# Will this change to a Trainium2 kernel pass its check?

The kernel runs 3 model parts in a row (retnet, t5enc, opt) on the 8 cores of one Trainium2 chip. It is written with Tile and Bass and kept as a source tree under src/, which a build step joins into one file. The check builds it, runs it in the instruction-level simulator with the race detector on, and compares the outputs with a reference. The source before the change passes.

## The change

~~~diff
--- a/src/common/consts.py
+++ b/src/common/consts.py
@@ -6,6 +6,8 @@
         nc = env.nc
         self.carve = Carve(env.arena, "const")
         square = lambda: self.carve.tile([P, P], BF16)
+        self.filler = env.arena.sbuf("send", [P, 512], BF16, 12288)
+        nc.vector.memset(self.filler, 1.0)
         self.identity, self.flip, self.mask = square(), square(), square()
         self.mean_model, self.mean_head = square(), square()
         one_where(nc, self.identity, step=-1, base=0)
--- a/src/common/heads.py
+++ b/src/common/heads.py
@@ -1,5 +1,5 @@
 from src.common.columns import Column, columns
-from src.common.kinds import ACT, ALU, BF16, P
+from src.common.kinds import ACT, BF16, P
 HEADS, WIDTH = 4, 64
 PAIRS = HEADS // 2
 class Heads:
@@ -32,8 +32,10 @@
     def query(bank, m):
         for h in (2 * m, 2 * m + 1):
             rows, out = half(h), heads.q[h][half(h), cols]
-            add = 0.0 if bias("q") is None else bias("q")[rows, m : m + 1]
-            nc.vector.tensor_scalar(out, bank[rows, :], add, scale, op0=ALU.add, op1=ALU.mult)
+            if bias("q") is None:
+                nc.scalar.activation(out, bank[rows, :], ACT.Copy, scale=scale)
+            else:
+                nc.scalar.activation(out, bank[rows, :], ACT.Identity, bias=bias("q")[rows, m : m + 1], scale=scale)
     parts = ((w.k, key), (w.v, value), (w.q, query))
     jobs = [Column(panels, m, lambda bank, m=m, f=f: f(bank, m)) for panels, f in parts for m in range(PAIRS)]
     return columns(env, jobs, hidden.natural, hidden.natural_view, chunk, banks, fan, last)
--- a/src/common/mm.py
+++ b/src/common/mm.py
@@ -1,4 +1,4 @@
-from src.common.kinds import ACT, ALU
+from src.common.kinds import ACT, ALU, F32, P
 from src.common.loom import pe_us
 def chain(nc, out, pairs):
     last = len(pairs) - 1
@@ -10,6 +10,10 @@
         nc.tensor.matmul(out, lhsT=weights, rhs=acts, start=i == 0, stop=i == last)
         if i % stride == stride - 1:
             yield pe_us(stride, cols)
+def warm(env, bank, matmuls):
+    out = env.arena.bank(bank, [P, 512], F32)
+    for _ in range(matmuls):
+        env.nc.tensor.matmul(out, lhsT=env.const.identity, rhs=env.const.filler, start=True, stop=True)
 class Evac:
     def __init__(self, nc, pattern="sv"):
         self.nc, self.pattern, self.turn = nc, pattern, 0
--- a/src/common/vectors.py
+++ b/src/common/vectors.py
@@ -1,4 +1,4 @@
-from src.common.kinds import BF16, F32, P
+from src.common.kinds import ALU, BF16, F32, P
 GROUPS = (
     ("retnet_g_a", 1, 16), ("retnet_g_m", 1, 16), ("t5enc_g_a", 1, 16), ("t5enc_g_m", 1, 16),
     (None, 4, 16),
@@ -6,7 +6,8 @@
     ("opt_b_up", 2, 8), ("opt_b_q", 2, 2), ("opt_b_k", 2, 2), ("opt_b_v", 2, 2),
 )
 class Vectors:
-    def __init__(self, env, bank):
+    def __init__(self, env, bank, factors):
+        self.factors = factors
         self.env, self.bank, self.where, row = env, bank, {}, 0
         for name, layers, rows in GROUPS:
             self.where[name] = (row, rows)
@@ -28,6 +29,11 @@
         turned = self.env.arena.bank(self.bank, [P, P], BF16)
         self.env.nc.tensor.transpose(turned, rows_in, self.env.const.identity)
         self.env.nc.vector.tensor_copy(self.cols[:, b * P : (b + 1) * P], turned)
+        for name, factor in self.factors.items():
+            first, rows = self.where[name]
+            if first // P == b:
+                cols = self.cols[:, first : first + 2 * rows]
+                self.env.nc.vector.tensor_scalar(cols, cols, factor, None, op0=ALU.mult)
     def later(self, b):
         rows_in = self.load(b)
         yield 12.0
--- a/src/opt/layer.py
+++ b/src/opt/layer.py
@@ -12,7 +12,8 @@
 class Opt:
     def __init__(self, env, layer, weights, x, bufs):
         self.env, self.layer, self.w, self.x, self.bufs = env, layer, weights, x, bufs
-        self.evac, self.first, self.second = Evac(env.nc), [None, None], [None, None]
+        self.evac, self.first, self.second = Evac(env.nc, "sv"), [None, None], [None, None]
+        self.evac_down = Evac(env.nc, "s")
         self.soft, self.banks = attend.softmax(env, bufs), Banks(env.arena, (0, 1, 2))
     def vec(self, name):
         return self.env.vectors.get(f"opt_{name}", self.layer)
@@ -38,7 +39,7 @@
     def down(self, c):
         self.second[c.index] = b = Boundary(self.env, c, 2)
         acts = [self.bufs.hid[c.index][:, e, :] for e in range(HIDDEN // P)]
-        return partial_sums(self.env, self.w.down, acts, b, self.banks, self.evac, c is CHUNKS[-1])
+        return partial_sums(self.env, self.w.down, acts, b, self.banks, self.evac_down, c is CHUNKS[-1])
     def finish(self, c):
         x, bias = self.x[c.index], self.vec("b_down")
         if self.layer + 1 < LAYERS:
--- a/src/opt/mlp.py
+++ b/src/opt/mlp.py
@@ -1,12 +1,9 @@
 from src.common.columns import Column, columns
-from src.common.kinds import ACT, ALU, P
+from src.common.kinds import ACT, P
 from src.opt.config import HIDDEN
 def up(env, panels, hidden, bias, out, banks, last):
     def relu(bank, m):
-        if m % 2:
-            env.nc.scalar.activation(out[:, m, :], bank, ACT.Relu, bias=bias[:, m : m + 1])
-        else:
-            env.nc.vector.tensor_scalar(out[:, m, :], bank, bias[:, m : m + 1], 0.0, op0=ALU.add, op1=ALU.max)
+        env.nc.scalar.activation(out[:, m, :], bank, ACT.Relu, bias=bias[:, m : m + 1])
     jobs = [Column(panels, m, lambda bank, m=m: relu(bank, m)) for m in range(HIDDEN // P)]
     return columns(env, jobs, hidden.by_owner, hidden.owner_view, hidden.chunk, banks, 3, last)
 
--- a/src/retnet/layer.py
+++ b/src/retnet/layer.py
@@ -14,7 +14,8 @@
 class Retnet:
     def __init__(self, env, weights):
         self.env, self.w, self.bufs = env, weights, Buffers(env)
-        self.evac, self.x = Evac(env.nc), streams(env, CHUNKS)
+        self.evac, self.x = Evac(env.nc, "s"), streams(env, CHUNKS)
+        self.evac_down = Evac(env.nc, "s")
         self.turn, self.tables = Banks(env.arena, (4, 5, 6)), Tables(env, self.bufs)
         self.hidden, self.attention = [None, None], [None, None]
         self.first, self.second = [None, None], [None, None]
@@ -28,7 +29,7 @@
     def scale(self, c, rows):
         ingest.scale(self.env, c, rows)
     def ingest(self, c, rows):
-        self.hidden[c.index] = yield from ingest.normed(self.env, c, rows, self.gain("retnet_g_a"), self.turn, self.evac)
+        self.hidden[c.index] = yield from ingest.normed(self.env, c, rows, self.gain("retnet_g_a"), self.turn, Evac(self.env.nc))
     def project(self, c, part):
         h, banks, last = self.hidden[c.index], self.env.banks, c is CHUNKS[-1]
         if part in ("q", "k"):
@@ -58,7 +59,7 @@
     def down(self, c):
         self.second[c.index] = b = Boundary(self.env, c, 4)
         acts = [self.bufs.hid[c.index][:, e, :] for e in range(VT)]
-        return partial_sums(self.env, self.w.down, acts, b, self.env.banks, self.evac, c is CHUNKS[-1])
+        return partial_sums(self.env, self.w.down, acts, b, self.env.banks, self.evac_down, c is CHUNKS[-1])
     def finish(self, c):
         x, env = self.x[c.index], self.env
         def norms(y):
--- a/src/schedule.py
+++ b/src/schedule.py
@@ -6,12 +6,14 @@
 from src.common.exchange import Exchange
 from src.common.kinds import BF16, CORES, ENGINES, KT, P
 from src.common.loom import Loom, in_turn
+from src.common.mm import warm
 from src.common.outputs import PIECES, PITCH, emit
 from src.common.settle import Turn
 from src.common.stream import Stream
 from src.common.tokens import LONG, SHORT
 from src.common.vectors import Vectors
 from src.opt import plan as opt_plan
+from src.opt.config import SCALE
 from src.opt.layer import Opt
 from src.retnet import plan as retnet_plan
 from src.retnet.layer import Retnet
@@ -36,7 +38,7 @@
     weights = [retnet_plan.Weights(env.ins), t5enc_plan.Weights(env.ins), *(opt_plan.Weights(env.ins, i) for i in range(2))]
     a, b = LONG
     env.const = Consts(env)
-    env.vectors = vectors = Vectors(env, bank=7)
+    env.vectors = vectors = Vectors(env, bank=7, factors={"opt_b_q": SCALE})
     ret = Retnet(env, weights[0])
     env.stream = Stream(env, [x for w in weights for x in w.loads])
     rows = [ret.load_rows(a)]
@@ -45,6 +47,7 @@
     env.stream.pump(1)
     rows.append(ret.load_rows(b))
     env.stream.pump()
+    warm(env, 6, 14)
     ret.scale(a, rows[0])
     vectors.turn(0, gains)
     loom.run(ret.ingest(a, rows[0]))
--- a/src/t5enc/layer.py
+++ b/src/t5enc/layer.py
@@ -14,7 +14,8 @@
 class T5enc:
     def __init__(self, env, weights, x):
         self.env, self.w, self.x, self.bufs = env, weights, x, Buffers(env)
-        self.evac, self.opt_x = Evac(env.nc), [None, None]
+        self.evac, self.opt_x = Evac(env.nc, "sv"), [None, None]
+        self.evac_down = Evac(env.nc, "s")
         self.first, self.second = [None, None], [None, None]
         self.soft = attend.softmax(env, self.bufs)
     def load_bias(self, behind):
@@ -36,7 +37,7 @@
     def down(self, c, banks):
         self.second[c.index] = b = Boundary(self.env, c, 4)
         acts = [self.bufs.hid[c.index][:, e, :] for e in range(HIDDEN // P)]
-        return partial_sums(self.env, self.w.down, acts, b, banks, self.evac, c is CHUNKS[-1])
+        return partial_sums(self.env, self.w.down, acts, b, banks, self.evac_down, c is CHUNKS[-1])
     def finish(self, c):
         return to_layer(self.env, self.second[c.index], self.x[c.index], None, self.opt_norms if c.index == 0 else lambda y: [])
     def opt_norms(self, y):
~~~

## Review

The diff places a new tile self.filler in a region named "send" at offset 12288 with 512 BF16 columns, and warm uses arena bank 6. Which other places in src use the arena's sbuf and bank calls or the name "send"?

~~~text
$ grep -rnE '\.sbuf\(|\.bank\(|"send"|Carve\(|class Arena|class Carve|"const"' src
src/retnet/ingest.py:8:ROWS_AT = (("send", 0), ("act", 18432))
src/retnet/ingest.py:13:        rows.append(env.arena.sbuf(region, [P, MODEL], BF16, at + j * 4096))
src/retnet/ingest.py:18:    stat = arena.sbuf("norm", [P, 4, count], F32, chunk.index * 64)
src/retnet/ingest.py:20:        junk, total = arena.sbuf("norm", [P, MODEL], BF16, 1024 + j % 2 * 4096), stat[:, 0, j : j + 1]
src/retnet/ingest.py:41:    rows = arena.sbuf("norm", [chunk.own, MODEL], BF16, 9216)
src/retnet/ingest.py:46:    turned = arena.bank(bank, [P, KT, chunk.own], BF16)
src/retnet/tables.py:6:        tile = lambda shape, dtype, at: env.arena.sbuf("att", shape, dtype, bufs.temp + at)
src/retnet/project.py:15:    temp = [arena.sbuf("att", [P, chunk.width], F32, bufs.temp + i * 1536) for i in range(4)]
src/retnet/project.py:33:        stat = env.arena.sbuf("att", [P, 2], F32, bufs.temp + 6144 + n * 32)
src/retnet/project.py:34:        wide = env.arena.sbuf("att", [P, VALUE], F32, bufs.temp + 6400 + n % 2 * 2048)
src/retnet/plan.py:14:        act = Carve(env.arena, "act")
src/retnet/plan.py:21:        att = Carve(env.arena, "att")
src/retnet/retention.py:19:            faded = self.env.arena.sbuf("att", [P, chunk.width], BF16, bufs.rows + r * 768)
src/retnet/retention.py:26:        self.square = arena.sbuf("att", [P, VT, chunk.width], BF16, bufs.squares)
src/retnet/retention.py:27:        self.raw = arena.sbuf("send", [P, VT, chunk.width], F32, 0)
src/retnet/retention.py:42:        var = arena.bank(self.stat_bank, [P, chunk.width], F32)
src/retnet/retention.py:44:        safe, scratch, self.scale = (arena.sbuf("send", [P, chunk.width], F32, 6144 + i * 1536) for i in range(3))
src/schedule.py:24:        flat = lambda name: arena.sbuf(name, [P, CORES * KT * 48], BF16)
src/common/norm.py:11:        return self.env.arena.sbuf("norm", shape, dtype, at)
src/common/norm.py:22:        mean = self.env.arena.bank(self.bank, [P, self.own], F32)
src/common/outputs.py:7:    rows = env.arena.sbuf("norm", [own, MODEL], BF16, ROWS)
src/common/outputs.py:10:        turned = env.arena.bank(bank, [own, half, P], BF16)
src/common/arena.py:8:    ("send", 15360),
src/common/arena.py:13:    ("const", 4352),
src/common/arena.py:16:class Arena:
src/common/arena.py:38:class Carve:
src/common/arena.py:42:        t = self.arena.sbuf(self.region, shape, dtype, self.at)
src/common/arena.py:53:        return self.arena.bank(self.indices[(self.turn - 1) % len(self.indices)], shape, dtype)
src/common/stream.py:45:            load.tile = self.env.arena.sbuf("ring", [P, load.k, load.width], BF16, at)
src/common/consts.py:7:        self.carve = Carve(env.arena, "const")
src/common/vectors.py:28:        turned = self.env.arena.bank(self.bank, [P, P], BF16)
src/common/attention.py:23:        return self.env.arena.sbuf("att", shape, dtype, self.at + at)
src/common/attention.py:43:        bank = arena.bank(self.score_banks[turn % len(self.score_banks)], [P, PARTS, 512 if width > 256 else 256], F32)[:, :, :width]
src/common/attention.py:57:        bank = self.env.arena.bank(self.turn_banks[turn % len(self.turn_banks)], [P, n * P], BF16)
src/common/attention.py:66:            self.mixed[unit.tile] = self.env.arena.bank(self.mix_bank, [P, HEADS, WIDTH], F32)
src/common/attention.py:81:        last = self.env.arena.bank(self.last_bank, [P, HEADS * WIDTH // P, P], BF16)
src/common/heads.py:44:        turned = env.arena.bank(turn_bank, [P, PAIRS, P], BF16)
src/common/boundary.py:11:        tile = self.arena.sbuf("send", [P, CORES, per, own], BF16, self.at)
src/common/boundary.py:42:        two = self.env.arena.sbuf("norm", [P, 6, self.size], BF16, 0)
src/common/boundary.py:43:        one = self.env.arena.sbuf("norm", [P, self.size], F32, 12 * self.size)
(46 lines in all)
~~~

The grep listed the users of "send": ingest rows from 0, retention's tiles, and the tile of src/common/boundary.py:11 at self.at; the diff adds the filler at 12288. "send" has 15360 bytes at src/common/arena.py:8. The same file allocates every region. How does Arena place tiles and banks, and does it track live tiles?

~~~text
$ cat -n src/common/arena.py | sed -n '1,60p'
1	from src.common.kinds import P, size_of
2	REGIONS = (
3	    ("ring", 65536),
4	    ("hidden0", 12288),
5	    ("hidden1", 12288),
6	    ("recv0", 12288),
7	    ("recv1", 12288),
8	    ("send", 15360),
9	    ("resid", 6144),
10	    ("norm", 19520),
11	    ("act", 30720),
12	    ("att", 21504),
13	    ("const", 4352),
14	)
15	BANK = 2048
16	class Arena:
17	    def __init__(self, sbuf, psum):
18	        self.pools, self.at, self.count = (sbuf, psum), {}, 0
19	        base = 0
20	        for name, size in REGIONS:
21	            self.at[name] = (base, size)
22	            base += size
23	        self.total = base
24	    def sbuf(self, region, shape, dtype, at=0):
25	        base, size = self.at[region]
26	        need = size_of(dtype)
27	        for n in shape[1:]:
28	            need *= n
29	        assert at + need <= size, (region, shape, at, need, size)
30	        return self._tile(self.pools[0], shape, dtype, base + at)
31	    def bank(self, index, shape, dtype):
32	        return self._tile(self.pools[1], shape, dtype, index * BANK)
33	    def _tile(self, pool, shape, dtype, offset):
34	        assert shape[0] <= P
35	        self.count += 1
36	        name = f"t{self.count}"
37	        return pool.tile(list(shape), dtype, name=name, tag=name, bufs=1, offset=offset)
38	class Carve:
39	    def __init__(self, arena, region, at=0):
40	        self.arena, self.region, self.at = arena, region, at
41	    def tile(self, shape, dtype):
42	        t = self.arena.sbuf(self.region, shape, dtype, self.at)
43	        need = size_of(dtype)
44	        for n in shape[1:]:
45	            need *= n
46	        self.at += -(-need // 32) * 32
47	        return t
48	class Banks:
49	    def __init__(self, arena, indices):
50	        self.arena, self.indices, self.turn = arena, indices, 0
51	    def take(self, shape, dtype):
52	        self.turn += 1
53	        return self.arena.bank(self.indices[(self.turn - 1) % len(self.indices)], shape, dtype)
~~~

The earlier grep placed a flat tile over an arena region at src/schedule.py:24, in the file where the diff adds the warm call and the factors. In what order do Consts, Vectors, the flat tiles and ingest come?

~~~text
$ cat -n src/schedule.py | sed -n '1,75p'
1	from contextlib import ExitStack
2	from src.common.arena import Arena, Banks
3	from src.common.boundary import SendRing
4	from src.common.consts import Consts
5	from src.common.env import Env
6	from src.common.exchange import Exchange
7	from src.common.kinds import BF16, CORES, ENGINES, KT, P
8	from src.common.loom import Loom, in_turn
9	from src.common.outputs import PIECES, PITCH, emit
10	from src.common.settle import Turn
11	from src.common.stream import Stream
12	from src.common.tokens import LONG, SHORT
13	from src.common.vectors import Vectors
14	from src.opt import plan as opt_plan
15	from src.opt.layer import Opt
16	from src.retnet import plan as retnet_plan
17	from src.retnet.layer import Retnet
18	from src.t5enc import plan as t5enc_plan
19	from src.t5enc.layer import T5enc
20	def run(tc, ins, outs):
21	    with ExitStack() as stack:
22	        arena = Arena(stack.enter_context(tc.sbuf_pool(name="arena", bufs=1)), stack.enter_context(tc.psum_pool(name="banks", bufs=1)))
23	        env = Env(tc, ins, outs, arena)
24	        flat = lambda name: arena.sbuf(name, [P, CORES * KT * 48], BF16)
25	        env.hidden, env.recv = [flat(f"hidden{c}") for c in range(2)], [flat(f"recv{c}") for c in range(2)]
26	        chunks = (LONG, LONG, SHORT)
27	        env.landing = [[env.nc.dram_tensor(f"rows{i}_{c.index}", [c.width, PIECES, PITCH], BF16)[:, :, :] for c in chunks[i]] for i in range(3)]
28	        receives = [*env.hidden, *env.recv, *(t for pair in env.landing for t in pair)]
29	        env.exchange = stack.enter_context(Exchange(tc, receives, slots=92))
30	        stack.enter_context(tc.manual_schedule(engines=ENGINES))
31	        env.loom, env.turn, env.sends = Loom(), Turn(), SendRing(arena)
32	        env.banks = Banks(arena, (0, 1, 2, 3))
33	        program(env)
34	def program(env):
35	    loom = env.loom
36	    weights = [retnet_plan.Weights(env.ins), t5enc_plan.Weights(env.ins), *(opt_plan.Weights(env.ins, i) for i in range(2))]
37	    a, b = LONG
38	    env.const = Consts(env)
39	    env.vectors = vectors = Vectors(env, bank=7)
40	    ret = Retnet(env, weights[0])
41	    env.stream = Stream(env, [x for w in weights for x in w.loads])
42	    rows = [ret.load_rows(a)]
43	    gains = vectors.load(0)
44	    ret.tables.load()
45	    env.stream.pump(1)
46	    rows.append(ret.load_rows(b))
47	    env.stream.pump()
48	    ret.scale(a, rows[0])
49	    vectors.turn(0, gains)
50	    loom.run(ret.ingest(a, rows[0]))
51	    ret.tables.rotation(ret.turn)
52	    ret.tables.decay()
53	    ret.scale(b, rows[1])
54	    loom.run(ret.project(a, "q"), ret.project(a, "k"))
55	    loom.braid((ret.project(a, "v"), 24), (ret.ingest(b, rows[1]), 16))
56	    env.pid = env.nc.gpsimd.partition_id()
57	    loom.spawn(ret.own_stream())
58	    loom.run(ret.scores(a), ret.mix(a))
59	    norm = loom.spawn(ret.head_norm(a))
60	    loom.run(ret.project(a, "gate"), ret.project(b, "q"))
61	    loom.join(norm)
62	    ret.finish_mix(a)
63	    loom.run(ret.project(b, "k"), ret.project_out(a))
64	    to_a = loom.spawn(ret.settle(a))
65	    for i in (1, 2):
66	        loom.spawn(vectors.later(i))
67	    loom.run(ret.project(b, "v"), ret.scores(b), ret.mix(b))
68	    norm = loom.spawn(ret.head_norm(b))
69	    loom.run(ret.project(b, "gate"))
70	    loom.join(norm)
71	    ret.finish_mix(b)
72	    loom.run(ret.project_out(b))
73	    to_b = loom.spawn(ret.settle(b))
74	    loom.run(ret.up(a, loom.join(to_a)), ret.down(a))
75	    done_a = loom.spawn(ret.finish(a))
~~~

The arena names tiles at fixed offsets without tracking bytes itself; src/schedule.py:38-54 orders Consts, Vectors, loads, scale, turn and ingest. Open: bytes at send 12288, bank 6, scaled bias columns, and Evac engines. Which columns does opt_b_q occupy, and is the scaled slice inside one block?

~~~text
$ cat -n src/common/vectors.py | sed -n '1,50p'
1	from src.common.kinds import BF16, F32, P
2	GROUPS = (
3	    ("retnet_g_a", 1, 16), ("retnet_g_m", 1, 16), ("t5enc_g_a", 1, 16), ("t5enc_g_m", 1, 16),
4	    (None, 4, 16),
5	    ("opt_g_a", 2, 16), ("opt_b_a", 2, 16), ("opt_g_m", 2, 16), ("opt_b_m", 2, 16), ("opt_b_o", 2, 16), ("opt_b_down", 2, 16),
6	    ("opt_b_up", 2, 8), ("opt_b_q", 2, 2), ("opt_b_k", 2, 2), ("opt_b_v", 2, 2),
7	)
8	class Vectors:
9	    def __init__(self, env, bank):
10	        self.env, self.bank, self.where, row = env, bank, {}, 0
11	        for name, layers, rows in GROUPS:
12	            self.where[name] = (row, rows)
13	            row += layers * rows
14	        self.blocks = -(-row // P)
15	        self.cols = env.const.carve.tile([P, self.blocks * P], F32)
16	    def load(self, b):
17	        nc, env = self.env.nc, self.env
18	        rows_in = env.const.carve.tile([P, P], BF16)
19	        nc.vector.memset(rows_in, 0.0)
20	        for name, layers, rows in GROUPS:
21	            first = self.where[name][0] - b * P
22	            if name and 0 <= first < P:
23	                src = env.ins[name]
24	                src = src.rearrange("l (m p) -> (l m) p", p=P) if layers > 1 else src.rearrange("(m p) -> m p", p=P)
25	                nc.scalar.dma_start(out=rows_in[first : first + layers * rows, :], in_=src)
26	        return rows_in
27	    def turn(self, b, rows_in):
28	        turned = self.env.arena.bank(self.bank, [P, P], BF16)
29	        self.env.nc.tensor.transpose(turned, rows_in, self.env.const.identity)
30	        self.env.nc.vector.tensor_copy(self.cols[:, b * P : (b + 1) * P], turned)
31	    def later(self, b):
32	        rows_in = self.load(b)
33	        yield 12.0
34	        self.turn(b, rows_in)
35	    def get(self, name, layer=0):
36	        first, rows = self.where[name]
37	        return self.cols[:, first + layer * rows : first + (layer + 1) * rows]
~~~

The grep found the rows tiles at src/retnet/ingest.py:8-13 in "send" from byte 0 with a pitch of 4096. How many such tiles are there per chunk, do they reach byte 12288, and how does the ingest use its bank and evac arguments?

~~~text
$ cat -n src/retnet/ingest.py | sed -n '1,60p'
1	from concourse import bass
2	from src.common.hidden import Local
3	from src.common.kinds import ACT, ALU, BF16, CORES, F32, KT, MODEL, P
4	from src.common.loom import pe_us
5	from src.common.rsqrt import rsqrt
6	from src.common.tokens import GRAIN
7	from src.retnet.config import EPS
8	ROWS_AT = (("send", 0), ("act", 18432))
9	def load_rows(env, chunk):
10	    rows = []
11	    for j in range(chunk.tiles):
12	        region, at = ROWS_AT[chunk.index]
13	        rows.append(env.arena.sbuf(region, [P, MODEL], BF16, at + j * 4096))
14	        env.nc.sync.dma_start(out=rows[j], in_=env.ins["retnet_x"][chunk.tile_cols(j), :])
15	    return rows
16	def scale(env, chunk, rows):
17	    nc, arena, count = env.nc, env.arena, chunk.tiles
18	    stat = arena.sbuf("norm", [P, 4, count], F32, chunk.index * 64)
19	    for j, x in enumerate(rows):
20	        junk, total = arena.sbuf("norm", [P, MODEL], BF16, 1024 + j % 2 * 4096), stat[:, 0, j : j + 1]
21	        if j == 1:
22	            nc.vector.scalar_tensor_tensor(junk, x, 1.0, x, op0=ALU.mult, op1=ALU.mult, accum_out=total)
23	        else:
24	            nc.scalar.activation(junk, x, ACT.Square, accum_out=total)
25	    nc.vector.tensor_scalar(stat[:, 1, :], stat[:, 0, :], 1.0 / MODEL, EPS, op0=ALU.mult, op1=ALU.add)
26	    rsqrt(nc, stat[:, 2, :], stat[:, 1, :], stat[:, 3, :])
27	    for j, x in enumerate(rows):
28	        nc.vector.tensor_scalar(x, x, stat[:, 2, j : j + 1], None, op0=ALU.mult)
29	def normed(env, chunk, rows, gain, banks, evac):
30	    nc, count = env.nc, chunk.tiles
31	    out = env.hidden[chunk.index].rearrange("p (k t) -> p k t", k=KT)
32	    for k in range(KT):
33	        turned = banks.take([P, chunk.width], BF16)
34	        for j in range(count):
35	            nc.tensor.transpose(turned[:, j * P : (j + 1) * P], rows[j][:, k * P : (k + 1) * P], env.const.identity)
36	        evac.scaled(out[:, k, :], turned, gain[:, k : k + 1])
37	        yield pe_us(count, P)
38	    return Local(out, chunk)
39	def own_rows(env, chunk, x, bank):
40	    nc, arena, pid = env.nc, env.arena, env.pid
41	    rows = arena.sbuf("norm", [chunk.own, MODEL], BF16, 9216)
42	    for j in range(chunk.tiles):
43	        src = env.ins["retnet_x"][chunk.tile_cols(j), :].rearrange("(r t) f -> r t f", r=CORES)
44	        nc.gpsimd.dma_start(out=rows[j * GRAIN : (j + 1) * GRAIN, :], in_=src[bass.ds(pid, 1), :, :].rearrange("r t f -> (r t) f"))
45	    yield 8.0
46	    turned = arena.bank(bank, [P, KT, chunk.own], BF16)
47	    for k in range(KT):
48	        nc.tensor.transpose(turned[:, k, :], rows[:, k * P : (k + 1) * P], env.const.identity[: chunk.own, : chunk.own])
49	    nc.vector.tensor_copy(x, turned)
~~~

The grep listed src/common/boundary.py:11 as a "send" tile at self.at. Where are LONG and SHORT set, and who are Evac's other users?

~~~text
$ grep -rnE 'LONG =|LONG,|SHORT =|SCALE|scale=|KT =|Evac|evac|class Chunk|def width|def own|PSUM|MODEL =|MODEL, |VT\b.*=|HIDDEN =|ACT =|ENGINES =|"q"' src
src/retnet/config.py:6:HIDDEN = 512
src/retnet/config.py:8:KEY_SCALE = 0.0625
src/retnet/layer.py:3:from src.common.mm import Evac
src/retnet/layer.py:17:        self.evac, self.x = Evac(env.nc), streams(env, CHUNKS)
src/retnet/layer.py:23:    def own_stream(self):
src/retnet/layer.py:31:        self.hidden[c.index] = yield from ingest.normed(self.env, c, rows, self.gain("retnet_g_a"), self.turn, self.evac)
src/retnet/layer.py:34:        if part in ("q", "k"):
src/retnet/layer.py:52:        return partial_sums(self.env, self.w.o, acts, b, self.env.banks, self.evac, c is CHUNKS[-1])
src/retnet/layer.py:61:        return partial_sums(self.env, self.w.down, acts, b, self.env.banks, self.evac, c is CHUNKS[-1])
src/retnet/ingest.py:3:from src.common.kinds import ACT, ALU, BF16, CORES, F32, KT, MODEL, P
src/retnet/ingest.py:25:    nc.vector.tensor_scalar(stat[:, 1, :], stat[:, 0, :], 1.0 / MODEL, EPS, op0=ALU.mult, op1=ALU.add)
src/retnet/ingest.py:29:def normed(env, chunk, rows, gain, banks, evac):
src/retnet/ingest.py:36:        evac.scaled(out[:, k, :], turned, gain[:, k : k + 1])
src/retnet/ingest.py:39:def own_rows(env, chunk, x, bank):
src/retnet/tables.py:2:from src.retnet.config import KEY_SCALE, TOKENS
src/retnet/tables.py:27:        nc.scalar.activation(wide, wide, ACT.Exp, scale=self.rate32)
src/retnet/tables.py:28:        nc.vector.tensor_scalar(wide, wide, KEY_SCALE, None, op0=ALU.mult)
src/retnet/plan.py:5:VT, TILES = VALUE // P, TOKENS // P
src/schedule.py:12:from src.common.tokens import LONG, SHORT
src/schedule.py:26:        chunks = (LONG, LONG, SHORT)
src/schedule.py:54:    loom.run(ret.project(a, "q"), ret.project(a, "k"))
src/schedule.py:60:    loom.run(ret.project(a, "gate"), ret.project(b, "q"))
src/common/mm.py:13:class Evac:
src/common/mm.py:26:            self.nc.scalar.activation(out, in_, ACT.Copy, scale=column)
src/common/tokens.py:3:class Chunk:
src/common/tokens.py:14:LONG = (Chunk(0, 0, 3, 0), Chunk(1, 3, 3, 1))
src/common/tokens.py:15:SHORT = (Chunk(0, 0, 2, 0), Chunk(1, 2, 1, 0, 2 * P * KT))
src/common/tokens.py:16:def owner_order(ap, tiles):
src/common/norm.py:4:SQ, SCALED, OUT, SCALE = 4096, 5632, 8704, 11776
src/common/norm.py:9:        self.wide = self.tile([P, KT, own], F32, SCALED)
src/common/norm.py:26:        v, scratch, out = (self.tile([P, self.own], F32, SCALE + i * 192) for i in range(3))
src/common/outputs.py:1:from src.common.kinds import BF16, CORES, KT, MODEL, P
src/common/project_out.py:4:def partial_sums(env, panels, acts, boundary, banks, evac, last):
src/common/project_out.py:12:            evac.copy(out[:, :, i, :], bank.rearrange("p (s t) -> p s t", s=CORES))
src/common/kinds.py:3:ACT = mybir.ActivationFunctionType
src/common/kinds.py:7:ENGINES = {ENGINE.PE, ENGINE.Activation, ENGINE.DVE, ENGINE.Pool, ENGINE.SP}
src/common/kinds.py:10:MODEL = 2048
src/common/kinds.py:11:KT = MODEL // P
src/common/consts.py:2:from src.common.kinds import ACT, ALU, BF16, MODEL, P
src/common/attention.py:4:from src.common.mm import Evac, chain
(63 lines in all)
~~~

In "send", rows of chunk 0 use the pitch 4096 for chunk.tiles 3 (src/common/tokens.py:14), so 3 times 4096 ends at 12288, where filler begins. opt_b_q starts at row 336 (64+64+6*32+16), inside block 2. How does Boundary place and send tiles that later cover the filler?

~~~text
$ cat -n src/common/boundary.py | sed -n '1,70p'
1	from src.common.kinds import ALU, BF16, CORES, F32, KT, P
2	SEND_BYTES = 15360
3	FLIGHT_US, ADD_US, SLOW_ADD_US = 6.5, 1.6, 3.6
4	class SendRing:
5	    def __init__(self, arena):
6	        self.arena, self.at = arena, 0
7	    def take(self, per, own):
8	        need = CORES * per * own * 2
9	        if self.at + need > SEND_BYTES:
10	            self.at = 0
11	        tile = self.arena.sbuf("send", [P, CORES, per, own], BF16, self.at)
12	        self.at += need
13	        return tile
14	class Boundary:
15	    def __init__(self, env, chunk, groups, slack=False):
16	        self.adder, self.add_us = (env.nc.gpsimd, SLOW_ADD_US) if slack else (env.nc.vector, ADD_US)
17	        self.env, self.chunk, self.groups, self.per = env, chunk, groups, KT // groups
18	        self.size = self.per * chunk.own
19	        whole, step = chunk.buffer(env.recv), CORES * self.size
20	        self.recv = [whole[:, g * step : (g + 1) * step].rearrange("p (r f) -> p r f", r=CORES) for g in range(groups)]
21	        self.slots = [env.exchange.slot() for _ in range(groups)]
22	        self.counts, self.sent = [0] * groups, [None] * groups
23	    def buffer(self):
24	        return self.env.sends.take(self.per, self.chunk.own)
25	    def send(self, g, tile):
26	        self.counts[g] = self.env.exchange.scatter(self.recv[g], tile.rearrange("p s i t -> p s (i t)"), self.slots[g])
27	        self.sent[g] = self.env.loom.clock
28	    def rows(self, g):
29	        return slice(g * self.per, (g + 1) * self.per)
30	    def add_to(self, x, bias, after):
31	        for g in range(self.groups):
32	            while self.sent[g] is None:
33	                yield 0.2
34	            yield max(0.0, self.sent[g] + FLIGHT_US - self.env.loom.clock)
35	            self.add_group(g, x, bias)
36	            if after:
37	                after(self.rows(g))
38	            yield self.add_us
39	    def add_group(self, g, x, bias):
40	        add, own, recv = self.adder.tensor_tensor, self.chunk.own, self.recv[g]
41	        self.env.exchange.arrived(self.slots[g], self.counts[g], recv)
42	        two = self.env.arena.sbuf("norm", [P, 6, self.size], BF16, 0)
43	        one = self.env.arena.sbuf("norm", [P, self.size], F32, 12 * self.size)
44	        add(two[:, 0:4, :], recv[:, 0:4, :], recv[:, 4:8, :], ALU.add)
45	        add(two[:, 4:6, :], two[:, 0:2, :], two[:, 2:4, :], ALU.add)
46	        add(one, two[:, 4, :], two[:, 5, :], ALU.add)
47	        mine = x[:, self.rows(g), :]
48	        add(mine, mine, one.rearrange("p (k t) -> p k t", t=own), ALU.add)
49	        if bias is not None:
50	            cols = bias[:, self.rows(g)].unsqueeze(2).broadcast_to([P, self.per, own])
51	            add(mine, mine, cols, ALU.add)
~~~

Alongside the boundary, the changed Evac patterns decide which engine fills a send tile. The class Evac starts at src/common/mm.py:13. Which engine and which ACT call does each pattern letter select?

~~~text
$ cat -n src/common/mm.py | sed -n '1,45p'
1	from src.common.kinds import ACT, ALU
2	from src.common.loom import pe_us
3	def chain(nc, out, pairs):
4	    last = len(pairs) - 1
5	    for i, (weights, acts) in enumerate(pairs):
6	        nc.tensor.matmul(out, lhsT=weights, rhs=acts, start=i == 0, stop=i == last)
7	def steps(nc, out, pairs, cols, stride=4):
8	    last = len(pairs) - 1
9	    for i, (weights, acts) in enumerate(pairs):
10	        nc.tensor.matmul(out, lhsT=weights, rhs=acts, start=i == 0, stop=i == last)
11	        if i % stride == stride - 1:
12	            yield pe_us(stride, cols)
13	class Evac:
14	    def __init__(self, nc, pattern="sv"):
15	        self.nc, self.pattern, self.turn = nc, pattern, 0
16	    def _scalar_next(self):
17	        self.turn += 1
18	        return self.pattern[(self.turn - 1) % len(self.pattern)] == "s"
19	    def copy(self, out, in_):
20	        if self._scalar_next():
21	            self.nc.scalar.activation(out, in_, ACT.Copy)
22	        else:
23	            self.nc.vector.tensor_copy(out, in_)
24	    def scaled(self, out, in_, column):
25	        if self._scalar_next():
26	            self.nc.scalar.activation(out, in_, ACT.Copy, scale=column)
27	        else:
28	            self.nc.vector.tensor_scalar(out, in_, column, None, op0=ALU.mult)
~~~

The diff imports SCALE from src.opt.config and applies it to the bias, while heads.py applies scale on the bank. Which scale reaches the query closure, and which tiles does it write?

~~~text
$ cat -n src/common/heads.py | sed -n '1,60p'
1	from src.common.columns import Column, columns
2	from src.common.kinds import ACT, ALU, BF16, P
3	HEADS, WIDTH = 4, 64
4	PAIRS = HEADS // 2
5	class Heads:
6	    def __init__(self, env, carve, tokens):
7	        self.q = [carve.tile([P, tokens], BF16) for _ in range(HEADS)]
8	        self.k = [carve.tile([P, tokens], BF16) for _ in range(PAIRS)]
9	        self.v = carve.tile([P, tokens // P, HEADS * WIDTH], BF16)
10	        self.v_flat = [carve.tile([P, 384], BF16) for _ in range(PAIRS)]
11	        self.pending = []
12	        for h, q in enumerate(self.q):
13	            env.nc.gpsimd.memset(q[half(h + 1), :], 0.0)
14	def half(h):
15	    return slice(h % 2 * WIDTH, h % 2 * WIDTH + WIDTH)
16	def project(env, w, hidden, heads, scale, bias, banks, turn_bank, fan, last):
17	    nc, chunk = env.nc, hidden.chunk
18	    cols = chunk.cols
19	    def key(bank, m):
20	        if bias("k") is None:
21	            nc.scalar.activation(heads.k[m][:, cols], bank, ACT.Copy)
22	        else:
23	            nc.scalar.activation(heads.k[m][:, cols], bank, ACT.Identity, bias=bias("k")[:, m : m + 1])
24	    def value(bank, m):
25	        out = heads.v_flat[m][:, : chunk.width]
26	        if bias("v") is None:
27	            nc.scalar.activation(out, bank, ACT.Copy)
28	        else:
29	            nc.scalar.activation(out, bank, ACT.Identity, bias=bias("v")[:, m : m + 1])
30	        if m == PAIRS - 1:
31	            heads.pending.append(env.loom.spawn(turn_values(env, chunk, heads, turn_bank)))
32	    def query(bank, m):
33	        for h in (2 * m, 2 * m + 1):
34	            rows, out = half(h), heads.q[h][half(h), cols]
35	            add = 0.0 if bias("q") is None else bias("q")[rows, m : m + 1]
36	            nc.vector.tensor_scalar(out, bank[rows, :], add, scale, op0=ALU.add, op1=ALU.mult)
37	    parts = ((w.k, key), (w.v, value), (w.q, query))
38	    jobs = [Column(panels, m, lambda bank, m=m, f=f: f(bank, m)) for panels, f in parts for m in range(PAIRS)]
39	    return columns(env, jobs, hidden.natural, hidden.natural_view, chunk, banks, fan, last)
40	def turn_values(env, chunk, heads, turn_bank):
41	    nc = env.nc
42	    yield 0.8
43	    for j in range(chunk.tiles):
44	        turned = env.arena.bank(turn_bank, [P, PAIRS, P], BF16)
45	        for m in range(PAIRS):
46	            nc.tensor.transpose(turned[:, m, :], heads.v_flat[m][:, j * P : (j + 1) * P], env.const.identity)
47	        nc.scalar.activation(heads.v[:, chunk.first_tile + j, :], turned.rearrange("p m e -> p (m e)"), ACT.Copy)
48	        yield 0.6
~~~

In copy, pattern "s" selects activation Copy, otherwise the vector copy; SendRing's fifth slot of 3072 bytes (8*4*48*2) covers filler at 12288. The value of scale is still not shown. How does exchange.py send tiles?

~~~text
$ grep -rnE '.*' src/common/exchange.py
1:from concourse.replica_groups import get_cc_xor_peer_info
2:from src.common.kinds import CORES, ENGINE
3:GROUPS = [list(range(CORES))]
4:ARMS = 256
5:class Exchange:
6:    def __init__(self, tc, receives, slots):
7:        self.tc = tc
8:        self.handle = tc.collective(replica_groups=GROUPS, shared_outs=receives, sems=slots)
9:        self.cc, self.used = None, 0
10:    def __enter__(self):
11:        self.cc = self.handle.__enter__()
12:        return self
13:    def __exit__(self, *error):
14:        return self.handle.__exit__(*error)
15:    def slot(self):
16:        self.used += 1
17:        return self.cc.sems[self.used - 1]
18:    def scatter(self, out, src, slot):
19:        return self.cc.remote_dma_broadcast_einops(out, src, remote_sem=slot, rearrange="R p S f -> S p R f")
20:    def gather(self, out, src, slot):
21:        return self.cc.remote_dma_broadcast_einops(out, src, remote_sem=slot, repeat="R p f -> S p R f")
22:    def to_root(self, parts):
23:        count = 0
24:        for arm in self.tc.SwitchCoreId([ENGINE.Pool], n=ARMS):
25:            rank = arm.logical % CORES
26:            root = get_cc_xor_peer_info(arm.logical, rank, node_id_4=arm.node_id_4) if rank else None
27:            if rank and int(arm) < CORES:
28:                count += root.peer_dma_mask.bit_count()
29:            for out, src, slot in parts:
30:                if rank:
31:                    to = dict(pid=root.peer_pid, routing_id=root.peer_routing_id, dma_engine_mask=root.peer_dma_mask)
32:                    self.cc.remote_dma(out(rank), src, remote_sem=slot, **to)
33:                else:
34:                    self.tc.nc.gpsimd.dma_start(out=out(0), in_=src)
35:        return count
36:    def arrived(self, slot, count, out):
37:        self.cc.wait_inc(slot, count, acquire=[out])
~~~

The q bias of heads.py:35 comes from a caller and the diff scales opt_b_q columns. Which scale do the callers pass, where is SCALE defined, and which lines call project, vectors.later or turn?

~~~text
$ grep -rnE 'SCALE|heads\.project|[^a-z]project\(|vectors\.|\.vec\b|opt_b|\.gain\(|semaphore|wait_ge|tile_critical|manual_' src
src/retnet/config.py:8:KEY_SCALE = 0.0625
src/retnet/layer.py:22:        return self.env.vectors.get(name)
src/retnet/layer.py:31:        self.hidden[c.index] = yield from ingest.normed(self.env, c, rows, self.gain("retnet_g_a"), self.turn, self.evac)
src/retnet/layer.py:32:    def project(self, c, part):
src/retnet/layer.py:54:        make = lambda x: Rms(self.env, x, c.own, self.gain("retnet_g_m"), None, EPS, NORM_BANK)
src/retnet/layer.py:66:            return [(c, lambda: Rms(env, y, c.own, self.gain("t5enc_g_a"), None, EPS, NORM_BANK))]
src/retnet/tables.py:2:from src.retnet.config import KEY_SCALE, TOKENS
src/retnet/tables.py:28:        nc.vector.tensor_scalar(wide, wide, KEY_SCALE, None, op0=ALU.mult)
src/schedule.py:30:        stack.enter_context(tc.manual_schedule(engines=ENGINES))
src/schedule.py:43:    gains = vectors.load(0)
src/schedule.py:49:    vectors.turn(0, gains)
src/schedule.py:54:    loom.run(ret.project(a, "q"), ret.project(a, "k"))
src/schedule.py:55:    loom.braid((ret.project(a, "v"), 24), (ret.ingest(b, rows[1]), 16))
src/schedule.py:60:    loom.run(ret.project(a, "gate"), ret.project(b, "q"))
src/schedule.py:63:    loom.run(ret.project(b, "k"), ret.project_out(a))
src/schedule.py:66:        loom.spawn(vectors.later(i))
src/schedule.py:67:    loom.run(ret.project(b, "v"), ret.scores(b), ret.mix(b))
src/schedule.py:69:    loom.run(ret.project(b, "gate"))
src/schedule.py:85:    loom.run(t5.project(a, hid))
src/schedule.py:88:    loom.run(t5.project(b, hid))
src/schedule.py:114:    loom.run(first.project(a, hidden[0]))
src/schedule.py:115:    loom.braid((first.attend(a), first.attend_steps(a)), (first.project(b, hidden[1]), 24))
src/schedule.py:127:        loom.run(second.project(c, loom.join(hidden[c.index])), second.attend(c))
src/common/norm.py:4:SQ, SCALED, OUT, SCALE = 4096, 5632, 8704, 11776
src/common/norm.py:9:        self.wide = self.tile([P, KT, own], F32, SCALED)
src/common/norm.py:26:        v, scratch, out = (self.tile([P, self.own], F32, SCALE + i * 192) for i in range(3))
src/common/stream.py:30:        self.lanes = [env.tc.alloc_semaphore(f"weights{i}") for i in range(LANES)]
src/common/stream.py:52:        with self.env.tc.tile_critical(name="weights", done={(lane, DONE * len(parts)): tiles}):
src/common/vectors.py:5:    ("opt_g_a", 2, 16), ("opt_b_a", 2, 16), ("opt_g_m", 2, 16), ("opt_b_m", 2, 16), ("opt_b_o", 2, 16), ("opt_b_down", 2, 16),
src/common/vectors.py:6:    ("opt_b_up", 2, 8), ("opt_b_q", 2, 2), ("opt_b_k", 2, 2), ("opt_b_v", 2, 2),
src/common/heads.py:16:def project(env, w, hidden, heads, scale, bias, banks, turn_bank, fan, last):
src/opt/config.py:7:SCALE = 0.125
src/opt/layer.py:10:from src.opt.config import CHUNKS, EPS, HIDDEN, LAYERS, SCALE
src/opt/layer.py:18:        return self.env.vectors.get(f"opt_{name}", self.layer)
src/opt/layer.py:19:    def project(self, c, hidden):
src/opt/layer.py:20:        bias, last = (lambda part: self.vec(f"b_{part}")), c is CHUNKS[-1]
src/opt/layer.py:21:        return heads.project(self.env, self.w, hidden, self.bufs.heads, SCALE, bias, self.banks, NORM_BANK, 3, last)
src/opt/layer.py:32:        get = lambda v: self.env.vectors.get(f"opt_{v}_{stage}", layer)
src/opt/layer.py:35:        return to_hidden(self.env, self.first[c.index], self.x[c.index], self.vec("b_o"), lambda x: self.norm(c, self.layer, "m"))
src/opt/layer.py:37:        return mlp.up(self.env, self.w.up, hidden, self.vec("b_up"), self.bufs.hid[c.index], self.banks, c is CHUNKS[-1])
(47 lines in all)
~~~

SCALE is 0.125 at src/opt/config.py:7, passed at src/opt/layer.py:21, and exchange sends through the collective handle without naming an evac engine. Filler stays referenced and warm's bank has no reader in mm.py. How does the library treat tiles placed at explicit offsets over an older tile?

~~~text
$ grep -rnE 'offset.*(overlap|tile|slot)|overlap.*(tile|releas|wait)|never read|not read|unread|no reader|auto.?release|implicit.*releas' docs
(library or docs, not printed)
~~~

The docs grep pointed to docs/trainium-docs/programming-models/02-tile.md:48: tiles with offsets may overlap, and Tile adds waits on a new tile's first write for older tiles on those bytes; the printed line was cut short there. No line showed how a written bank without a reader is treated, nor the stream's queue order. Does the changed kernel pass the check?

## Verdict

1. The change adds filler and warm matmuls, scales the opt_b_q columns in advance, and moves evacuations to the scalar engine.
2. Filler takes 512*2 = 1024 bytes at send 12288, ending at 13312 of 15360. Rows of chunk 0 end at 3*4096 = 12288 (src/retnet/ingest.py:13, src/common/tokens.py:14). Chunk 1 rows lie in "act". SendRing covers the filler later (src/common/boundary.py:7-13); warm is issued before ingest, and Tile adds waits between overlapping offset tiles.
3. Warm writes bank 6 on PE before Banks (4,5,6) takes it in ingest, where PE transposes write it first (ingest.py:33-35). That Tile accepts a bank without a reader was not read; it is likely harmless.
4. The opt_b_q rows start at 64+64+192+16 = 336 and cover 2*2 = 4 columns, all in block 2 (256 to 383). The neighbours b_up and b_k are untouched. SCALE is 0.125 (src/opt/config.py:7), passed at src/opt/layer.py:21, so bank*scale + bias*scale equals (bank+bias)*scale. The multiply follows the copy on the vector engine in turn.
5. Evac "s" selects activation Copy (src/common/mm.py:19-28) with the same values; scatter does not name an evac engine, and slots and counts stay.
6. The scalar queue carries more work, but the order in the program stays. src/common/stream.py's lane waits were not read, so a deadlock there stays open and weighs most; it is judged unlikely.

Forecast: passes.

## The check

~~~text
tile_stack_retnet_t5enc_opt.py: 44 modules, 1456 lines
Relative error of output 0 in the simulator: 5.472e-03
Relative error of output 1 in the simulator: 7.207e-03
Relative error of output 2 in the simulator: 8.827e-03
1 passed
~~~

## What the pass rests on

The check passed with errors up to 8.827e-03, which does not show why. The filler begins at offset 12288, just past the rows of chunk 0, whose loads stand before warm in the program. Line 48 of 02-tile.md was cut short: what happens to an older tile that is still used after overlapping bytes are written?

~~~text
$ cat -n docs/trainium-docs/programming-models/02-tile.md | sed -n '46,66p'
(library or docs, not printed)
~~~

Line 48 says a new tile's first write waits until older tiles on its bytes had their last use, so a lower filler offset would likely only delay the rows. The scaling of opt_b_q has a firmer guard, the block test in src/common/vectors.py. Does multiplying before block 2 is written fail the check?

In src/common/vectors.py the test first // P == b lets the in-place multiply of columns 336 to 339 run only in turn(2), after the copy that writes block 2. Without it, turn(0), called at the start of the program, already reads these columns while only block 0 (columns 0 to 127) of self.cols is written. The simulator should stop the vector engine's tensor_scalar as a read of uninitialized SBUF. A part of the tile has been written by then, so the build likely accepts the kernel.

~~~diff
--- a/src/common/vectors.py
+++ b/src/common/vectors.py
@@ -31,7 +31,7 @@
         self.env.nc.vector.tensor_copy(self.cols[:, b * P : (b + 1) * P], turned)
         for name, factor in self.factors.items():
             first, rows = self.where[name]
-            if first // P == b:
+            if first >= 0:
                 cols = self.cols[:, first : first + 2 * rows]
                 self.env.nc.vector.tensor_scalar(cols, cols, factor, None, op0=ALU.mult)
     def later(self, b):
~~~

The build should succeed, and the run should stop in the simulator with an uninitialized read at the tensor_scalar in turn of src/common/vectors.py, called with block 0; likely no race or deadlock is named.

~~~text
tile_stack_retnet_t5enc_opt.py: 44 modules, 1456 lines
E   concourse.bass_interp.WorkerFailure: Worker process crashed during simulation: 1 (exit code 1), 2 (exit code 1), 3 (exit code 1), 4 (exit code 1), 5 (exit code 1), 6 (exit code 1), 7 (exit code 1), 8 (exit code 1)
E   Worker 1 raised RuntimeError: Attempt to read data for sbuf tensor t12_128 (id: 17) accessed memory that's uninitialized [len(self.mem_ids) = 616]
E   caused by RuntimeError: in instruction I-281: OpDebugInfo(OpDebugInfoData { op_name: None, tensorizer_id: None, filename: Some("tile_stack_retnet_t5enc_opt.py"), lineno: Some(507), bass_funcname: Some("common_vectors__Vectors.turn"), kernel_name: Some("test_tile_stack_retnet_t5enc_opt:timed_kernel"), 
E   (The other workers' errors are in this exception's `raised`, and on stderr.)
1 failed
~~~

## Why

In src/common/vectors.py, the test `first // P == b` holds the in-place multiply of the opt_b_q columns (336 to 339 of `self.cols`) back until `turn(2)`, after the `tensor_copy` that writes block 2. With `first >= 0` in its place the kernel still built, but all eight workers crashed; worker 1 reported an uninitialized read of SBUF tensor t12_128 in `Vectors.turn`. The message names no block, but `turn(0)` is the first call in src/schedule.py. That run bears out this guard alone; no run isolates the filler at "send" 12288, the warm matmuls in bank 6 or the moved evacuations.

In these runs, the kernel held where columns of `self.cols` were read after the copy that writes their block, and failed where `turn(0)` read columns of block 2 before that copy.

Read before the verdict: src/common/arena.py:1-60, src/schedule.py:1-75, src/common/vectors.py:1-50, src/retnet/ingest.py:1-60, src/common/boundary.py:1-70, src/common/mm.py:1-45, src/common/heads.py:1-60.
